# Will this change to a Trainium2 kernel pass its check?

The kernel runs 3 model parts in a row (aimv2, helium, llama1b) on the 8 cores of one Trainium2 chip. It is written with Tile and Bass and kept as a source tree under src/, which a build step joins into one file. The check builds it, runs it in the instruction-level simulator with the race detector on, and compares the outputs with a reference. The source before the change passes.

## The change

~~~diff
--- a/src/helium/loads.py
+++ b/src/helium/loads.py
@@ -11,11 +11,11 @@
 def load_angles(k, b):
     loads = [(raw, raw[:], k.ins[name][:, :].rearrange("(t p) c -> p t c", p=P)) for raw, name in ((b.cosn, "helium_cos"), (b.sinn, "helium_sin"))]
     k.stream.load("load_angles", loads)
-def load_queries(k, b):
-    k.stream.load("load_helium_q", rows(k, b, 0)[:1])
 def load_front(k, b, after):
     low, high = rows(k, b, 0), rows(k, b, 1)
-    k.stream.load("load_helium", [low[1], low[2], high[0], high[1], high[2]], after=after)
+    k.stream.load("load_helium", [low[1], low[0], high[1], high[0]], after=after)
+def load_values(k, b, half):
+    k.stream.load("load_helium_v", rows(k, b, half)[2:], queue="scalar")
 def load_back(k, b, after):
     src = k.ins["helium_w_o"][:, :].rearrange("(k p) c -> p k c", p=P)
     k.stream.load("load_helium_o", pieces(b.wo, b.wo[:], src, 8), after=after)
--- a/src/llama1b/loads.py
+++ b/src/llama1b/loads.py
@@ -1,5 +1,5 @@
 from src.common.stream import pieces
-from src.common.types import P
+from src.common.types import CORES, P
 from src.llama1b.config import SEQS
 def load_cache(k, c, which, halves, after):
     src = k.ins[{"k": "llama1b_k_past", "v": "llama1b_v_past"}[which]][:, 0, :, :].rearrange("b (p t) e -> p b t e", p=P)
@@ -8,11 +8,15 @@
     k.stream.load("load_cache", [both[i] for i in halves], after=after)
 def pairs(ap):
     return ap.rearrange("(r p j) c -> p r (j c)", p=P, j=2)
+def queries(k, c, half):
+    r = slice(half * CORES // 2, (half + 1) * CORES // 2)
+    return c.wq, c.wq[:].rearrange("p (r j) c -> p r (j c)", j=2)[:, r, :], pairs(k.ins["llama1b_w_q"][:, :])[:, r, :]
 def load_queries(k, c, after):
-    k.stream.load("load_llama1b", [(c.wq, c.wq[:].rearrange("p (r j) c -> p r (j c)", j=2), pairs(k.ins["llama1b_w_q"][:, :]))], after=after)
+    k.stream.load("load_llama1b", [queries(k, c, 0)], after=after)
 def load_front(k, c, after):
     ins = k.ins
-    loads = [(c.wkv, c.wkv[:, :, i, :, :].rearrange("p r j c -> p r (j c)"), pairs(ins[f"llama1b_w_{name}"][:, :])) for i, name in enumerate("kv")]
+    loads = [queries(k, c, 1)]
+    loads += [(c.wkv, c.wkv[:, :, i, :, :].rearrange("p r j c -> p r (j c)"), pairs(ins[f"llama1b_w_{name}"][:, :])) for i, name in enumerate("kv")]
     for raw, name in ((c.cosn, "cos"), (c.sinn, "sin")):
         loads.append((raw, raw[:], ins[f"llama1b_{name}"][0:1, :].to_broadcast([P, 32])))
     k.stream.load("load_llama1b", loads, after=after)
--- a/src/schedule.py
+++ b/src/schedule.py
@@ -45,7 +45,7 @@
     return [
         (a_loads.load_entry, a),
         (consts.first,), (warm, 7, 3), CUT,
-        (a_loads.load_index,), (a_loads.load_mlp, a), (h_loads.load_angles, b), (h_loads.load_queries, b),
+        (a_loads.load_index,), (a_loads.load_mlp, a), (h_loads.load_angles, b),
         (warm, 7, 4), (turn, a, 0), (copy, a, 0, dve), (squares, a, 0), (warm, 7, 3), CUT,
         (gains.turn, 7, 1), (warm, 7, 1), CUT,
         (turn, a, 1), (copy, a, 1, dve), (squares, a, 1), (turn, a, 2), (copy, a, 2, dve), (squares, a, 2), (warm, 7, 1),
@@ -74,10 +74,10 @@
         (gains.turn, 4, 2), (divide, a, 0), gain(dve, a.wg, range(1)), (warm, 4, 1),
         (project, a, 1), (send_x1, a, 1), (weights, a, 0), (copy, a, 0, act), gain(dve, a.wg, range(1, 5)), (warm, 4, 2), (mix, a, 0),
         (project, a, 2), (send_x1, a, 2), gain(dve, a.wg, range(5, 8)), gain(act, a.wu, range(2)),
-        (project, a, 3), (send_x1, a, 3), (send_mix, a, 0), (h_loads.load_front, b, [a.x1s[3]]), (l_loads.load_cache, c, "k", [0], [a.x1s[3]]), gain(act, a.wu, range(2, 4)), (warm, 4, 6),
+        (project, a, 3), (send_x1, a, 3), (send_mix, a, 0), (h_loads.load_front, b, [a.x1s[3]]), (h_loads.load_values, b, 0), gain(act, a.wu, range(2, 4)), (warm, 4, 6),
         (sq, a, 1, dve), gain(dve, a.wu, range(4, 8)),
         (up, a, 1, 0, range(4)), (sums, a, 1), (roots, a, 1), (up, a, 1, 0, range(4, 8)), (halve, a, 1), (activate, a, 1), (up, a, 1, 1), (multiply, a, 1),
-        (turn, a, 1), (down, a, 1, dve, act), (send_down, a, 1),
+        (turn, a, 1), (down, a, 1, dve, act), (send_down, a, 1), (h_loads.load_values, b, 1),
         (sq, a, 2, dve), (up, a, 2, 0), (h_weights.twice, b), (sums, a, 2), (roots, a, 2), scale(dve, 0, range(3)), (halve, a, 2), (activate, a, 2),
         (up, a, 2, 1), (sq, a, 3, act), scale(dve, 0, (3, 4)), (multiply, a, 2), (h_weights.angles, b, (4, 5)), (warm, 2, 3), (turn, a, 2),
         scale(act, 1, range(4)), (project, a, 0), scale(dve, 0, (5, 6, 7)), (warm, 2, 1),
@@ -97,18 +97,18 @@
         (products, a, b, 0, 0), (rounded, b, 0, 0), (sums, b, 0), (roots, b, 0), (products, a, b, 0, 1), (swap, b, 0, 0),
         (products, a, b, 0, 2), (rounded, b, 0, 1), (rotate, b, 0, 0), (swap, b, 0, 1), (values, b, 0), (spread, b, 0), (table, b, 0), (rotate, b, 0, 1), (own, a, b, 0),
         (warm, 4, 3),
-        (scores, b, 0, 0), (scores, b, 0, 1), (exponents, b, 0, 0), (exponents, b, 0, 1), (fold, a, 2), (send_z, a, 2), (warm, 5, 4),
-        (divide, b, 0, 0), (divide, b, 0, 1), (weights, b, 0, 0, dve), (weights, b, 0, 1, act), (warm, 5, 1), *mix(0, 0), *mix(0, 1), (turn, a, 3),
-        (down, a, 3, dve, act), (a_up.squares, a, 0, act), (up, a, 0, 0), keys[0], (a_up.sums, a, 0), (a_up.roots, a, 0), (a_up.halve, a, 0), (a_up.activate, a, 0),
+        (scores, b, 0, 0), (scores, b, 0, 1), (exponents, b, 0, 0), (exponents, b, 0, 1), (fold, a, 2), (warm, 5, 4),
+        (divide, b, 0, 0), (divide, b, 0, 1), (weights, b, 0, 0, dve), (weights, b, 0, 1, act), (warm, 5, 1), *mix(0, 0), *mix(0, 1), (send_z, a, 2), (turn, a, 3),
+        (down, a, 3, dve, act), (a_up.squares, a, 0, act), (up, a, 0, 0), (a_up.sums, a, 0), (a_up.roots, a, 0), (a_up.halve, a, 0), (a_up.activate, a, 0),
         (up, a, 0, 1), (send_down, a, 3), (a_up.multiply, a, 0), (a_fold.all_rows, a, 1, act, 3),
         (h_project.run, b, 0), (l_loads.load_front, c, [b.mixb[0]]),
         (sq, a, b, 1, dve), (l_enter.pick, b, c), (l_enter.send, c), (products, a, b, 1, 0), (rounded, b, 1, 0), (sums, b, 1), (roots, b, 1),
         (products, a, b, 1, 1), (swap, b, 1, 0), (products, a, b, 1, 2), (rounded, b, 1, 1), (rotate, b, 1, 0), (swap, b, 1, 1), (values, b, 1),
         (spread, b, 1), (table, b, 1), (rotate, b, 1, 1), (own, a, b, 1), (fold, a, 3), (send_z, a, 3),
         (scores, b, 1, 0), (scores, b, 1, 1), (turn, a, 0), (l_qkv.tables, c),
-        (l_enter.gain, c), (l_loads.load_cache, c, "k", [1], [c.xR]), (l_loads.load_cache, c, "v", [0, 1], [c.xR]), (l_loads.load_back, c, [c.xR]), (exponents, b, 1, 0), (exponents, b, 1, 1),
+        (l_enter.gain, c), (l_loads.load_cache, c, "k", [0, 1], [c.xR]), (l_loads.load_cache, c, "v", [0, 1], [c.xR]), (l_loads.load_back, c, [c.xR]), (exponents, b, 1, 0), (exponents, b, 1, 1),
         (l_qkv.products, c, 0), (l_enter.sums, c), (l_enter.roots, c), (l_qkv.scale_tables, c), (divide, b, 1, 0), (divide, b, 1, 1),
-        (l_qkv.products, c, 1), (l_qkv.rotate, c), (weights, b, 1, 0, act), (weights, b, 1, 1, act), keys[1], keys[2], *mix(1, 0), *mix(1, 1),
+        (l_qkv.products, c, 1), (l_qkv.rotate, c), (weights, b, 1, 0, act), (weights, b, 1, 1, act), keys[0], keys[1], keys[2], *mix(1, 0), *mix(1, 1),
         (l_scores.spread, c), keys[3], (sq, a, b, 2, dve), (products, a, b, 2, 0), (rounded, b, 2, 0), (products, a, b, 2, 1), (sums, b, 2), (roots, b, 2),
         (swap, b, 2, 0), (products, a, b, 2, 2), (rounded, b, 2, 1), (rotate, b, 2, 0), (values, b, 2), (spread, b, 2), (swap, b, 2, 1), (table, b, 2),
         (rotate, b, 2, 1), (own, a, b, 2),
~~~

## Review

The change regroups the helium loads, puts the helium v loads on the scalar queue, splits the llama1b wq load by half, loads kc[0] later, and moves keys[0] and send_z(a, 2). What does schedule.py build in its first part, and in which order do the steps stand?

~~~text
$ cat -n src/schedule.py | sed -n '1,75p'
1	from contextlib import ExitStack
2	from src import outputs
3	from src.aimv2 import attention as a_att
4	from src.aimv2 import fold as a_fold
5	from src.aimv2 import loads as a_loads
6	from src.aimv2 import mlp_down as a_down
7	from src.aimv2 import mlp_up as a_up
8	from src.aimv2 import norm as a_norm
9	from src.aimv2 import plan as a_plan
10	from src.aimv2 import project as a_project
11	from src.aimv2 import qkv as a_qkv
12	from src.common import arena, consts, exchange, gains
13	from src.common.core import Core
14	from src.common.play import CUT, play
15	from src.common.warm import warm
16	from src.helium import attention as h_att
17	from src.helium import loads as h_loads
18	from src.helium import norm as h_norm
19	from src.helium import plan as h_plan
20	from src.helium import project as h_project
21	from src.helium import qkv as h_qkv
22	from src.helium import weights as h_weights
23	from src.llama1b import cache as l_cache
24	from src.llama1b import enter as l_enter
25	from src.llama1b import loads as l_loads
26	from src.llama1b import mix as l_mix
27	from src.llama1b import plan as l_plan
28	from src.llama1b import project as l_project
29	from src.llama1b import qkv as l_qkv
30	from src.llama1b import scores as l_scores
31	def run(tc, ins, outs):
32	    with ExitStack() as stack:
33	        k = Core(tc, ins, outs, stack)
34	        a = a_plan.Plan(k.arena)
35	        b = h_plan.Plan(k.arena, a.receive_end)
36	        c = l_plan.Plan(k.arena, b.work_end, b.receive_end)
37	        k.gains = gains.Gains(k.arena, k.consts.end, arena.CONSTS_END)
38	        with exchange.opened(tc, a.received + b.received + c.received, 32) as k.exchange, tc.manual_schedule():
39	            play(k, "enter", enter(k, a, b, c))
40	            play(k, "aimv2", aimv2(k, a, b, c))
41	            play(k, "helium", helium(k, a, b, c))
42	def enter(k, a, b, c):
43	    dve = k.dve
44	    turn, copy, squares = a_norm.turn, a_norm.copy, a_norm.squares
45	    return [
46	        (a_loads.load_entry, a),
47	        (consts.first,), (warm, 7, 3), CUT,
48	        (a_loads.load_index,), (a_loads.load_mlp, a), (h_loads.load_angles, b), (h_loads.load_queries, b),
49	        (warm, 7, 4), (turn, a, 0), (copy, a, 0, dve), (squares, a, 0), (warm, 7, 3), CUT,
50	        (gains.turn, 7, 1), (warm, 7, 1), CUT,
51	        (turn, a, 1), (copy, a, 1, dve), (squares, a, 1), (turn, a, 2), (copy, a, 2, dve), (squares, a, 2), (warm, 7, 1),
52	        (turn, a, 3), (copy, a, 3, dve), (squares, a, 3), (warm, 7, 4), (a_norm.roots, a),
53	        (a_loads.load_own, a),
54	        (consts.rest,), (h_weights.constants, b), CUT,
55	    ]
56	def aimv2(k, a, b, c):
57	    act, dve = k.act, k.dve
58	    scores, exponents, copy, mix, send_mix = a_att.scores, a_att.exponents, a_att.copy, a_att.mix, a_att.send
59	    divide, weights = a_att.divide, a_att.weights
60	    project, send_x1 = a_project.run, a_project.send
61	    gain = lambda lane, w, tiles: (a_up.gains, a, lane, w, tiles)
62	    scale = lambda lane, half, tiles: (h_weights.scale, b, lane, half, tiles)
63	    sq, up, sums, roots = a_up.squares, a_up.products, a_up.sums, a_up.roots
64	    halve, activate, multiply, turn, down, send_down = a_up.halve, a_up.activate, a_up.multiply, a_up.turn, a_down.run, a_down.send
65	    queries, keys, values = a_qkv.copy_queries, a_qkv.copy_keys, a_qkv.copy_values
66	    return [
67	        (a_qkv.gains_qk, a), (a_qkv.gains_v, a), (a_norm.diagonals, a), (a_qkv.products_qk, a),
68	        (a_qkv.products_v, a, range(6)), (queries, a, 1, 1), (keys, a), (queries, a, 2, 2),
69	        (scores, a, 1), (a_qkv.products_v, a, (6, 7)), (scores, a, 2), (scores, a, 3), (exponents, a, 1), (values, a),
70	        (queries, a, 0, 1), (scores, a, 0), (exponents, a, 2),
71	        (warm, 4, 2), (divide, a, 1), (weights, a, 1), (exponents, a, 3), (warm, 5, 2), (copy, a, 1, dve), (mix, a, 1), (send_mix, a, 1),
72	        (divide, a, 2), (weights, a, 2), (warm, 6, 1), (copy, a, 2, act), (exponents, a, 0), (mix, a, 2), (send_mix, a, 2),
73	        (divide, a, 3), (weights, a, 3), (warm, 5, 2), (copy, a, 3, dve), (mix, a, 3), (send_mix, a, 3),
74	        (gains.turn, 4, 2), (divide, a, 0), gain(dve, a.wg, range(1)), (warm, 4, 1),
75	        (project, a, 1), (send_x1, a, 1), (weights, a, 0), (copy, a, 0, act), gain(dve, a.wg, range(1, 5)), (warm, 4, 2), (mix, a, 0),
~~~

The first part lists the enter steps and the start of aimv2; load_queries of helium stands on line 48. The order of the steps after line 75 is not yet shown. What does the rest of schedule.py hold?

~~~text
$ cat -n src/schedule.py | sed -n '76,140p'
76	        (project, a, 2), (send_x1, a, 2), gain(dve, a.wg, range(5, 8)), gain(act, a.wu, range(2)),
77	        (project, a, 3), (send_x1, a, 3), (send_mix, a, 0), (h_loads.load_front, b, [a.x1s[3]]), (l_loads.load_cache, c, "k", [0], [a.x1s[3]]), gain(act, a.wu, range(2, 4)), (warm, 4, 6),
78	        (sq, a, 1, dve), gain(dve, a.wu, range(4, 8)),
79	        (up, a, 1, 0, range(4)), (sums, a, 1), (roots, a, 1), (up, a, 1, 0, range(4, 8)), (halve, a, 1), (activate, a, 1), (up, a, 1, 1), (multiply, a, 1),
80	        (turn, a, 1), (down, a, 1, dve, act), (send_down, a, 1),
81	        (sq, a, 2, dve), (up, a, 2, 0), (h_weights.twice, b), (sums, a, 2), (roots, a, 2), scale(dve, 0, range(3)), (halve, a, 2), (activate, a, 2),
82	        (up, a, 2, 1), (sq, a, 3, act), scale(dve, 0, (3, 4)), (multiply, a, 2), (h_weights.angles, b, (4, 5)), (warm, 2, 3), (turn, a, 2),
83	        scale(act, 1, range(4)), (project, a, 0), scale(dve, 0, (5, 6, 7)), (warm, 2, 1),
84	        (a_fold.run, a, 1), (a_fold.send, a, 1), scale(dve, 1, (5, 6, 7)), (down, a, 2, act, act),
85	        (send_down, a, 2), scale(act, 1, (4,)), (h_weights.add_up, b, range(4)), (up, a, 3, 0), (sums, a, 3), (roots, a, 3),
86	        (h_weights.add_up, b, (5, 6, 7, 4)), (halve, a, 3), (activate, a, 3), (up, a, 3, 1), (send_x1, a, 0), (multiply, a, 3), (warm, 7, 1),
87	    ]
88	def helium(k, a, b, c):
89	    act, dve = k.act, k.dve
90	    scores, exponents, divide, weights, keys = h_att.scores, h_att.exponents, h_att.divide, h_att.weights, l_cache.steps(k, c)
91	    up, turn, down, send_down, fold, send_z = a_up.products, a_up.turn, a_down.run, a_down.send, a_fold.run, a_fold.send
92	    sq, products, sums, roots, rounded, spread = h_norm.squares, h_qkv.products, h_norm.sums, h_norm.roots, h_qkv.rounded, h_norm.spread
93	    swap, values, table, rotate, own = h_qkv.swap, h_qkv.values, h_norm.table, h_qkv.rotate, h_project.own_columns
94	    mix = lambda t, h: [(h_att.mix, b, t, h), (h_att.send, b, t, h)]
95	    return [
96	        (sq, a, b, 0, act), (h_loads.load_back, b, [a.zR[0]]), (l_loads.load_queries, c, [a.zR[0]]),
97	        (products, a, b, 0, 0), (rounded, b, 0, 0), (sums, b, 0), (roots, b, 0), (products, a, b, 0, 1), (swap, b, 0, 0),
98	        (products, a, b, 0, 2), (rounded, b, 0, 1), (rotate, b, 0, 0), (swap, b, 0, 1), (values, b, 0), (spread, b, 0), (table, b, 0), (rotate, b, 0, 1), (own, a, b, 0),
99	        (warm, 4, 3),
100	        (scores, b, 0, 0), (scores, b, 0, 1), (exponents, b, 0, 0), (exponents, b, 0, 1), (fold, a, 2), (send_z, a, 2), (warm, 5, 4),
101	        (divide, b, 0, 0), (divide, b, 0, 1), (weights, b, 0, 0, dve), (weights, b, 0, 1, act), (warm, 5, 1), *mix(0, 0), *mix(0, 1), (turn, a, 3),
102	        (down, a, 3, dve, act), (a_up.squares, a, 0, act), (up, a, 0, 0), keys[0], (a_up.sums, a, 0), (a_up.roots, a, 0), (a_up.halve, a, 0), (a_up.activate, a, 0),
103	        (up, a, 0, 1), (send_down, a, 3), (a_up.multiply, a, 0), (a_fold.all_rows, a, 1, act, 3),
104	        (h_project.run, b, 0), (l_loads.load_front, c, [b.mixb[0]]),
105	        (sq, a, b, 1, dve), (l_enter.pick, b, c), (l_enter.send, c), (products, a, b, 1, 0), (rounded, b, 1, 0), (sums, b, 1), (roots, b, 1),
106	        (products, a, b, 1, 1), (swap, b, 1, 0), (products, a, b, 1, 2), (rounded, b, 1, 1), (rotate, b, 1, 0), (swap, b, 1, 1), (values, b, 1),
107	        (spread, b, 1), (table, b, 1), (rotate, b, 1, 1), (own, a, b, 1), (fold, a, 3), (send_z, a, 3),
108	        (scores, b, 1, 0), (scores, b, 1, 1), (turn, a, 0), (l_qkv.tables, c),
109	        (l_enter.gain, c), (l_loads.load_cache, c, "k", [1], [c.xR]), (l_loads.load_cache, c, "v", [0, 1], [c.xR]), (l_loads.load_back, c, [c.xR]), (exponents, b, 1, 0), (exponents, b, 1, 1),
110	        (l_qkv.products, c, 0), (l_enter.sums, c), (l_enter.roots, c), (l_qkv.scale_tables, c), (divide, b, 1, 0), (divide, b, 1, 1),
111	        (l_qkv.products, c, 1), (l_qkv.rotate, c), (weights, b, 1, 0, act), (weights, b, 1, 1, act), keys[1], keys[2], *mix(1, 0), *mix(1, 1),
112	        (l_scores.spread, c), keys[3], (sq, a, b, 2, dve), (products, a, b, 2, 0), (rounded, b, 2, 0), (products, a, b, 2, 1), (sums, b, 2), (roots, b, 2),
113	        (swap, b, 2, 0), (products, a, b, 2, 2), (rounded, b, 2, 1), (rotate, b, 2, 0), (values, b, 2), (spread, b, 2), (swap, b, 2, 1), (table, b, 2),
114	        (rotate, b, 2, 1), (own, a, b, 2),
115	        (h_project.send, b, 0), (outputs.store_y0, a, 1), (outputs.store_y1, b, 0), (l_scores.scores, c), (scores, b, 2, 0), (scores, b, 2, 1), (l_scores.exponents, c), (exponents, b, 2, 0), (l_scores.divide, c),
116	        (down, a, 0, act, act), (a_fold.turn_rows, a, 2, 1), (send_down, a, 0), (exponents, b, 2, 1), (l_mix.turn, c), (warm, 0, 1), (divide, b, 2, 0),
117	        (l_mix.values, c), (weights, b, 2, 0, act), (divide, b, 2, 1), (a_fold.copy_rows, a, 2, dve, 1), (l_mix.lift, c), (l_mix.send, c), *mix(2, 0), (weights, b, 2, 1, dve),
118	        (warm, 2, 1), *mix(2, 1), (warm, 2, 1),
119	        (h_project.run, b, 1), (h_project.send, b, 1), (outputs.store_y0, a, 2),
120	        (l_project.run, b, c), (outputs.send_y2, c), (fold, a, 0), (h_project.run_first, b, 2), (a_fold.rows, a, 0), (a_fold.send_rows, a, 0),
121	        (h_project.run_half, b, 2, 0), (h_project.send_half, b, 0), (h_project.run_half, b, 2, 1), (h_project.send_half, b, 1),
122	        (a_fold.all_rows, a, 3, dve, 0), (outputs.close,), (outputs.store_last, a, b, c),
123	    ]
~~~

The order of the steps in schedule.py is known; the loads themselves are not. What does src/helium/loads.py load, into which tiles and pieces?

~~~text
$ cat -n src/helium/loads.py | sed -n '1,40p'
1	from src.common.stream import pieces
2	from src.common.types import P
3	from src.helium.config import HEADS
4	def rows(k, b, half):
5	    w, first = ((b.wqkv, 0), (b.wtwin, 1024))[half]
6	    loads = []
7	    for c, n, name in ((0, HEADS * P, "q"), (HEADS * P, P, "k"), (HEADS * P + P, P, "v")):
8	        src = k.ins[f"helium_w_{name}"][first : first + 1024, :].rearrange("(k p) c -> p k c", p=P)
9	        loads.append((w, w[:, :, c : c + n], src))
10	    return loads
11	def load_angles(k, b):
12	    loads = [(raw, raw[:], k.ins[name][:, :].rearrange("(t p) c -> p t c", p=P)) for raw, name in ((b.cosn, "helium_cos"), (b.sinn, "helium_sin"))]
13	    k.stream.load("load_angles", loads)
14	def load_queries(k, b):
15	    k.stream.load("load_helium_q", rows(k, b, 0)[:1])
16	def load_front(k, b, after):
17	    low, high = rows(k, b, 0), rows(k, b, 1)
18	    k.stream.load("load_helium", [low[1], low[2], high[0], high[1], high[2]], after=after)
19	def load_back(k, b, after):
20	    src = k.ins["helium_w_o"][:, :].rearrange("(k p) c -> p k c", p=P)
21	    k.stream.load("load_helium_o", pieces(b.wo, b.wo[:], src, 8), after=after)
~~~

rows gives q, k and v for both halves, into wqkv and wtwin. How does src/common/stream.py issue a load, which queues does it take, and what do the arguments after and queue do?

~~~text
$ cat -n src/common/stream.py | sed -n '1,70p'
1	RING = 12
2	class Stream:
3	    def __init__(self, tc):
4	        self.tc, self.nc = tc, tc.nc
5	        self.ring = [tc.alloc_semaphore(f"load{i}") for i in range(RING)]
6	        self.next = 0
7	    def load(self, name, loads, queue="sync", after=()):
8	        done, count, engine = {}, {}, getattr(self.nc, queue)
9	        with self.tc.tile_critical(name=name, done=done):
10	            if after:
11	                engine.keepalive_nop([engine.lower_ap(t[:]) for t in after])
12	                done[self.ring[self.next % RING], 16] = [t[:] for t in after]
13	            for tensor, dst, src in loads:
14	                i = self.next % RING
15	                self.next += 1
16	                count[i] = count.get(i, 0) + 16
17	                engine.dma_start(dst, src).then_inc(self.ring[i], 16)
18	                done.setdefault((self.ring[i], count[i]), []).append(tensor[:])
19	def pieces(tensor, dst, src, step):
20	    n = dst.shape[1]
21	    return [(tensor, dst[:, i : min(i + step, n)], src[:, i : min(i + step, n)]) for i in range(0, n, step)]
~~~

The load wraps its DMAs in one tile_critical, takes the next of 12 ring semaphores per DMA, and issues on the sync queue unless queue says otherwise. Hazards to follow: a ring semaphore met by DMAs of two queues, an unguarded overwrite of wqkv or wtwin since load_values has no after, and a wait on a cut of one tile. The steps keys[0] and send_z(a, 2) move too. How does src/common/arena.py place tiles, and which banks does it give the steps?

~~~text
$ cat -n src/common/arena.py | sed -n '1,80p'
1	from types import SimpleNamespace
2	from src.common.types import BF16, F32, P
3	SLAB = 207 * 1024
4	BANKS = 8
5	K = 1024
6	ENTRY, ENTRY_KEYS, ENTRY_END = 0, 16 * K, 24 * K
7	WEIGHTS1, WEIGHTS1_END = 24 * K, 49 * K
8	WORK1, WORK1_END = 49 * K, 88 * K
9	SOFTMAX1 = WORK1
10	HEADS1 = WORK1 + 8 * K
11	HIDDEN1, HIDDEN1_END = WORK1 + 12 * K, WORK1 + 12 * K + 7040
12	DOWN1 = WORK1_END - 11 * K
13	WEIGHTS2, WEIGHTS2_END = 88 * K, 112 * K
14	TWIN2, TWIN2_END = WEIGHTS2 + 8 * K, WEIGHTS2 + 16 * K
15	WORK2, WORK2_END = 112 * K, 132 * K
16	CONSTS, CONSTS_END = 132 * K, 136 * K
17	RECEIVE, RECEIVE_END = 136 * K, 206 * K
18	assert RECEIVE_END <= SLAB
19	AIMV2 = SimpleNamespace(
20	    rows=(0, 1, 2, 3), q=4, k=5, v=6, table=7,
21	    scores=(0, 1, 2, 3), weights=(4, 7), mix=(5, 6), project=(7, 1, 2, 3),
22	    gate=(4, 4, 6, 4), up=(5, 5, 7, 5), hidden=(0, 1), third=(4, 4, 6, 4), down=((6, 7), (2, 3), (2, 3), (2, 3)),
23	    fold=(2, 6, 2, 2), out=(2, 3, 3, 3),
24	)
25	HELIUM = SimpleNamespace(
26	    norm=(1, 0), raw=((6, 7), (6, 7), (4, 5)), swapped=(4, 5, 7), scores=((6, 7), (6, 7), (4, 5)), weights=(0, 1), project=(2, 5), halves=(7, 6),
27	)
28	LLAMA1B = SimpleNamespace(chain=3, qkv=2, past=2, values=2, keys=(6, 4, 5, 2))
29	class Arena:
30	    def __init__(self, nc, stack):
31	        self.nc = nc
32	        self.slab = stack.enter_context(nc.sbuf_tensor("slab", [P, SLAB // 2], BF16))
33	        self.base = nc.sbuf_base - SLAB
34	        self.bank = [stack.enter_context(nc.psum_tensor(f"bank{i}", [P, 512], F32)) for i in range(BANKS)]
35	        self.used = {}
36	    def place(self, name, shape, dtype, at, end=SLAB):
37	        size = 2 if dtype == BF16 else 4
38	        for n in shape[1:]:
39	            size *= n
40	        assert at % 64 == 0 and at + size <= end, (name, at, size, end)
41	        tensor = self.nc.alloc_sbuf_tensor_at(name, list(shape), dtype, offset=self.base + at)
42	        self.used[name] = (at, at + size)
43	        return tensor, -(-(at + size) // 64) * 64
44	    def lay(self, places, at, end, prefix=""):
45	        out = {}
46	        for name, (shape, dtype) in places.items():
47	            out[name], at = self.place(prefix + name, shape, dtype, at, end)
48	        return out, at
49	def wide(bank):
50	    return bank.bitcast(BF16)
~~~

keys[0] has bank 6, which is also a scores bank of helium. How does src/llama1b/cache.py build the steps keys[0] to keys[3], and which cache tiles and engines do they use?

~~~text
$ cat -n src/llama1b/cache.py | sed -n '1,70p'
1	from src.common.arena import LLAMA1B, wide
2	from src.common.types import P
3	from src.llama1b.config import HEAD, PAIRS, SEQS, TILES
4	BANKS = LLAMA1B.keys
5	def turn(k, c, first, number, lane, copy):
6	    nc, bank, half = k.nc, k.bank[number], c.kc[first // (PAIRS // 2)]
7	    k.take(k.pe, number)
8	    out = wide(bank)[:].rearrange("p (j t c) -> p j t c", j=2, t=TILES)
9	    for j in range(2):
10	        for t in range(TILES):
11	            for s in range(2):
12	                keys = half[:, (2 * (first + j) + s) % (SEQS // 2), t, :]
13	                inst = nc.tensor.transpose(out[s * HEAD : (s + 1) * HEAD, j, t, :], keys, k.consts.ident[:])
14	    n = k.pe.add(inst)
15	    k.pe.over(half)
16	    lane.wait(n)
17	    dst = c.keysT[:, first : first + 2, :].rearrange("p j (t c) -> p j t c", t=TILES)
18	    c.at["keys", first] = k.give(lane.add(copy(dst, out)), number)
19	    lane.over(bank, c.keysT)
20	def steps(k, c):
21	    act, dve = (k.act, k.nc.scalar.copy), (k.dve, k.nc.vector.tensor_copy)
22	    return [(turn, c, 2 * i, BANKS[i], *(act, act, act, dve)[i]) for i in range(4)]
~~~

The keys step takes its bank, gives it back, and lists kc and keysT by over. In load, done maps a ring semaphore and a count to the tile of each DMA. What do docs say of tile_critical and done?

~~~text
$ grep -rnE 'tile_critical|done=|keepalive_nop' docs
(library or docs, not printed)
~~~

The page 02-tile.md has a part on critical sections and done. When may two sections share a semaphore?

~~~text
$ cat -n docs/trainium-docs/programming-models/02-tile.md | sed -n '116,175p'
(library or docs, not printed)
~~~

For a section with done=, the page says that an increment of a listed semaphore, unless it comes from another core, is held until the count of the section before is reached, and that Tile orders the body's instructions behind what came before the section on their tensors. How does src/helium/weights.py scale, add and read the halves wqkv and wtwin, and on which engines?

~~~text
$ cat -n src/helium/weights.py | sed -n '1,70p'
1	from src.common.types import ACT, ALU, P
2	from src.helium.config import GAIN, TILES
3	def scale(k, b, lane, half, tiles):
4	    tensor = (b.wqkv, b.wtwin)[half]
5	    k.take(lane, "gains2")
6	    for i in tiles:
7	        w, column = tensor[:, i, :], GAIN + 8 * half + i
8	        g = k.consts.gains2[:, column : column + 1]
9	        if lane is k.act:
10	            n = lane.add(k.nc.scalar.activation(w, w, ACT.Copy, scale=g))
11	        else:
12	            n = lane.add(k.nc.vector.tensor_scalar(w, w, g, None, ALU.mult))
13	        b.at["scaled", half, i] = n
14	    lane.over(tensor)
15	def add_up(k, b, tiles):
16	    for i in tiles:
17	        k.dve.wait(b.at.get(("scaled", 0, i)), b.at["scaled", 1, i])
18	        b.at["added", i] = k.dve.add(k.nc.vector.tensor_tensor(b.wqkv[:, i, :], b.wqkv[:, i, :], b.wtwin[:, i, :], ALU.add))
19	    k.dve.over(b.wqkv, b.wtwin)
20	def twice(k, b):
21	    for i, raw in enumerate((b.cosn, b.sinn)):
22	        for s in range(2):
23	            n = k.pool.add(k.nc.gpsimd.tensor_copy(b.twice[:, i, :, :, s], raw[:]))
24	    b.at["twice"] = n
25	    k.pool.over(b.cosn, b.sinn, b.twice)
26	def angles(k, b, numbers):
27	    nc = k.nc
28	    k.pe.wait(b.at["twice"])
29	    for i, number in enumerate(numbers):
30	        bank = k.bank[number]
31	        k.take(k.pe, number)
32	        for t in range(TILES):
33	            source = b.twice[:, i, t, :, :].rearrange("p i s -> p (i s)")
34	            inst = nc.tensor.matmul(bank[:, t * P : (t + 1) * P], source, k.consts.ident[:], start=t == 0, stop=t == TILES - 1)
35	        n = k.pe.add(inst)
36	        k.pe.over(b.twice)
37	        k.act.wait(n)
38	        n = k.act.add(nc.scalar.copy(b.angles[:, i, :], bank[:, 0 : TILES * P]))
39	        k.give(n, number, "angles")
40	        k.act.over(bank, b.angles)
41	def constants(k, b):
42	    k.pool.add(k.nc.gpsimd.memset(b.onesf[:], 1.0))
43	    k.pool.over(b.onesf)
~~~

scale lists the whole half by over, and add_up waits for the scaled marks. How does src/common/play.py cut the steps into sections, and where do loads and sends fall?

~~~text
$ cat -n src/common/play.py | sed -n '1,80p'
1	CUT = "cut"
2	OUTSIDE = ("send", "store", "load", "close")
3	def play(k, name, steps):
4	    inside, count = [], 0
5	    def flush():
6	        nonlocal count
7	        if inside:
8	            with k.section(f"{name}{count}"):
9	                for fn, *args in inside:
10	                    fn(k, *args)
11	            inside.clear()
12	            count += 1
13	    for step in steps:
14	        if step == CUT:
15	            flush()
16	        elif step[0].__name__.split("__")[-1].startswith(OUTSIDE):
17	            flush()
18	            step[0](k, *step[1:])
19	        else:
20	            inside.append(step)
21	    flush()
~~~

In play.py a step named send or load closes the section, so moving send_z(a, 2) joins scores to mix(0, 0) in one section, and an edge by which Tile ordered tiles is gone. load_values counts as a load. Which banks do the mix, divide and weights steps of src/helium/attention.py take and give, next to bank 6 of keys[0]?

~~~text
$ cat -n src/helium/attention.py | sed -n '1,65p'
1	from src.common import attention
2	from src.common.arena import HELIUM
3	from src.common.types import P
4	from src.helium.config import HEADS
5	def slot(t, h):
6	    return (t * HEADS + h) % 4
7	def scores(k, b, t, h):
8	    nc, number, i, keys = k.nc, HELIUM.scores[t][h], t * HEADS + h, (t + 1) * P
9	    bank = k.bank[number]
10	    k.take(k.pe, number)
11	    k.pe.wait(b.at["rotated", t])
12	    nc.tensor.matmul(bank[:, 0:keys], b.qkT[:, h, t * P : keys], b.qkT[:, HEADS, 0:keys], start=True, stop=False)
13	    b.at["scored", i] = k.pe.add(nc.tensor.matmul(bank[:, t * P : keys], k.consts.ident[:], k.consts.causal[:], start=False, stop=True))
14	    k.pe.over(b.qkT, bank)
15	def exponents(k, b, t, h):
16	    number, i, keys = HELIUM.scores[t][h], t * HEADS + h, (t + 1) * P
17	    k.take(k.act, ("P", slot(t, h)))
18	    scale = (b.rq[t], b.at["scale", t], b.shift[i])
19	    b.at["powered", i] = attention.exponents(k, number, keys, b.nmax[i], b.P[slot(t, h)], b.rsum[i], b.at["scored", i], scale)
20	    k.act.over(b.rq[t])
21	def divide(k, b, t, h):
22	    i = t * HEADS + h
23	    b.at["divided", i] = attention.divide(k, (t + 1) * P, b.P[slot(t, h)], b.rsum[i], b.rinv[i], b.at["powered", i])
24	def weights(k, b, t, h, lane):
25	    number, i, keys, s = HELIUM.weights[h], t * HEADS + h, (t + 1) * P, slot(t, h)
26	    n = attention.turn(k, number, keys, b.P[s], b.at.get(("divided", i)))
27	    k.give(n, ("P", s))
28	    k.take(lane, ("PT", s))
29	    b.at["copied", i] = attention.copy(k, number, keys, b.PT[s], n, lane)
30	def mix(k, b, t, h):
31	    number, i, s = HELIUM.scores[t][h], t * HEADS + h, slot(t, h)
32	    bank = k.bank[number]
33	    n = attention.mix(k, number, (t + 1) * P, b.v, b.PT[s], b.at["copied", i], b.at["scaled", t])
34	    k.give(n, ("PT", s))
35	    k.act.wait(n)
36	    k.give(k.act.add(k.nc.scalar.copy((b.mixsa, b.mixsb)[h][t][:], bank[:, 0:P])), number)
37	    k.act.over(bank, (b.mixsa, b.mixsb)[h][t])
38	def send(k, b, t, h):
39	    k.exchange.gather((b.mixa, b.mixb)[h][t][:], (b.mixsa, b.mixsb)[h][t][:], "R p c -> S p R c")
~~~

The helium steps hand their marks and banks to the shared attention steps. Which waits do turn, copy, divide and mix in src/common/attention.py place inside one section?

~~~text
$ cat -n src/common/attention.py | sed -n '1,60p'
1	from src.common import matmul, softmax
2	from src.common.arena import wide
3	from src.common.types import ALU, P
4	def exponents(k, number, keys, nmax, weights, total, scored, scale=None):
5	    nc, bank = k.nc, k.bank[number]
6	    k.dve.wait(scored)
7	    n = k.dve.add(softmax.negated_max(nc, nmax[:], bank[:, 0:keys]))
8	    factor, shift = 1.0, nmax
9	    if scale:
10	        factors, ready, shift = scale
11	        k.dve.wait(n, ready)
12	        n = k.dve.add(nc.vector.tensor_scalar(shift[:], nmax[:], factors[:], None, ALU.mult))
13	        k.dve.over(nmax, factors)
14	        factor = factors[:]
15	    k.act.wait(n)
16	    n = k.act.add(softmax.exponents(nc, weights[:, 0:keys], bank[:, 0:keys], shift[:], total[:], factor))
17	    k.act.over(bank, shift, weights, total)
18	    return k.give(n, number)
19	def turned(bank, keys):
20	    return wide(bank)[:, 0:keys].rearrange("p (j c) -> p j c", c=P)
21	def divide(k, keys, weights, total, inverse, powered):
22	    k.dve.wait(powered)
23	    n = softmax.divide(k, weights[:, 0:keys], total[:], inverse[:])
24	    k.dve.over(weights, total, inverse)
25	    return n
26	def turn(k, number, keys, weights, divided):
27	    bank = k.bank[number]
28	    k.take(k.pe, number)
29	    k.pe.wait(divided)
30	    n = k.pe.add(matmul.turn_blocks(k.nc, turned(bank, keys), weights, k.consts.ident, matmul.even_blocks(keys // P)))
31	    k.pe.over(weights, bank)
32	    return n
33	def copy(k, number, keys, out, ready, lane):
34	    bank = k.bank[number]
35	    lane.wait(ready)
36	    src, dst = turned(bank, keys), out[:, 0 : keys // P, :]
37	    inst = k.nc.scalar.copy(dst, src) if lane is k.act else k.nc.vector.tensor_copy(dst, src)
38	    n = k.give(lane.add(inst), number)
39	    lane.over(bank, out)
40	    return n
41	def mix(k, number, keys, values, weights, *ready):
42	    k.take(k.pe, number)
43	    k.pe.wait(*ready)
44	    pairs = [(values[:, j, :], weights[:, j, :]) for j in range(keys // P)]
45	    n = k.pe.add(matmul.accumulate(k.nc, k.bank[number][:, 0:P], pairs))
46	    k.pe.over(weights, values, k.bank[number])
47	    return n
~~~

common/attention.py showed waits on scored, powered, divided and copied marks and takes on banks 0, 1, 6 and 7, so the joined section orders itself on those lines. Not read: softmax.py. Does the changed kernel pass the build, the race detector and the comparison?

## Verdict

1. The change moves the helium q load into load_front, puts both v loads on the scalar queue, splits wq by r, delays kc[0] and keys[0], and moves send_z(a, 2).
2. Ring semaphores: stream.py shares 12 between the queues. For sections with done=, the Tile page holds an increment of a listed semaphore, unless it comes from another core, until the count of the section before is complete, so two queues likely do not mix counts; a cycle is unlikely.
3. Weights: rows still gives q, k and v for both halves, and all of them precede scale. Each load lists the whole tile in done, so scale waits for every part. load_values has no after, but that only paced the loads.
4. wq: halves r 0-3 and 4-7 cover all rows, and both loads precede products.
5. Joined section (play.py flushes at a send): turn waits for divided, mix for copied and scaled, and banks pass by take and give. This weighs most; softmax.py, which makes the divided mark, was not read and stays open.
6. keys[0] now takes bank 6 after exponents gave it and gives it back before mix(1, 0); keysT and kc are listed by over. spread and keys[3] follow.
7. fold(2) still precedes send_z. The kernel likely passes.

Forecast: passes.

## The check

~~~text
tile_stack_aimv2_helium_llama1b.py: 45 modules, 1728 lines
Relative error of output 0 in the simulator: 3.684e-03
Relative error of output 1 in the simulator: 6.046e-03
Relative error of output 2 in the simulator: 7.646e-03
1 passed
~~~

## What the pass rests on

The check passed, and the race detector reported nothing in the joined section. The mark powered now stands between exponents and divide of tile 0 in one section, where the flush for send_z(a, 2) stood before. Which engine does softmax.divide use, and does it wait for anything of its own?

~~~text
$ grep -rnE . src/common/softmax.py
1:from src.common.types import ACT, ALU, X
2:def negated_max(nc, out, scores):
3:    return nc.vector.tensor_reduce(out, scores, axis=X, op=ALU.max, negate=True)
4:def exponents(nc, out, scores, negated, total, scale=1.0):
5:    return nc.scalar.activation(out, scores, ACT.Exp, bias=negated, scale=scale, accum_out=total)
6:def divide(k, p, total, inverse):
7:    n = k.dve.add(k.nc.vector.reciprocal(inverse, total))
8:    k.dve.wait(n)
9:    return k.dve.add(k.nc.vector.tensor_scalar(p, p, inverse, None, ALU.mult))
~~~

softmax.py lines 6 to 9 answer it: divide runs on k.dve and waits there only between its reciprocal and its product. Line 22 of common/attention.py is the wait on powered. With that wait removed for tile 0 of helium alone, what does the check report in the joined section?

In the joined section, exponents writes P and rsum of tile 0 on the Activation engine, and divide reads both on k.dve. Before the change, send_z(a, 2) closed the section between them and Tile ordered the two edges. Now both stand in one body, and Tile adds no waits between the instructions of one body, so the wait on powered is the guard that was read. Without it for tile 0, the reciprocal of rsum and the product on P are unordered with the exponentials, and the race detector should report it.

~~~diff
--- a/src/helium/attention.py
+++ b/src/helium/attention.py
@@ -20,7 +20,7 @@
     k.act.over(b.rq[t])
 def divide(k, b, t, h):
     i = t * HEADS + h
-    b.at["divided", i] = attention.divide(k, (t + 1) * P, b.P[slot(t, h)], b.rsum[i], b.rinv[i], b.at["powered", i])
+    b.at["divided", i] = attention.divide(k, (t + 1) * P, b.P[slot(t, h)], b.rsum[i], b.rinv[i], b.at["powered", i] if t else None)
 def weights(k, b, t, h, lane):
     number, i, keys, s = HELIUM.weights[h], t * HEADS + h, (t + 1) * P, slot(t, h)
     n = attention.turn(k, number, keys, b.P[s], b.at.get(("divided", i)))
~~~

The build should succeed, and the simulator should stop with a RaceCondition between the Activation write and the vector engine's read of h_rsum0, or else of h_P0, in the joined helium section.

~~~text
tile_stack_aimv2_helium_llama1b.py: 45 modules, 1728 lines
E   concourse.bass_interp.WorkerRaceCondition: Worker process crashed during simulation: 1 (exit code 1), 2 (exit code 1), 3 (exit code 1), 4 (exit code 1), 5 (exit code 1), 6 (exit code 1), 7 (exit code 1), 8 (exit code 1)
E   Worker 1 raised bass_rust.RaceCondition: Single-core race (core 0)
E   READ(timed_kernel/h_rsum0_271) without proper synchronization with prior op WRITE(timed_kernel/h_rsum0_271) which is Activation instruction #60, but this READ is only synchronized with Activation instructions through #59.
E   Prior Instruction I-1427 : ACT Activation wait:S[dve]>=120 out=[dt.bfloat16@timed_kernel/h_P0_284_set:[[384, 128], [1, 128]], dt.float32@timed_kernel/h_rsum0_271_set:[[1, 128], [1, 1]]] in=[dt.float32@bank6_set:[[512, 128], [1, 128]], dt.float32@timed_kernel/h_shift0_259_set:[[1, 128], [1, 1]], dt.float32@timed_kernel/h_rq0_256_set:[[1, 128], [1, 1]], 0] func=ActivationFunctionType.Exp  update:S[act]++1 layer=timed_kernel
E   Current Instruction I-1448 : DVE Reciprocal out=[dt.float32@timed_kernel/h_rinv0_277_set:[[1, 128], [1, 1]]] in=[dt.float32@timed_kernel/h_rsum0_271_set:[[1, 128], [1, 1]]]  update:S[dve]++1 layer=timed_kernel
E   Prior WRITE AP: PhysicalAccessPattern(ap=[[1, 128], [1, 1]], offset=0, dtype=dt.float32, dynamic_ap_info=None, memref='timed_kernel/h_rsum0_271', memsetref='timed_kernel/h_rsum0_271_set', shape_register=None, bass_ap=None)
E   Current READ AP: PhysicalAccessPattern(ap=[[1, 128], [1, 1]], offset=0, dtype=dt.float32, dynamic_ap_info=None, memref='timed_kernel/h_rsum0_271', memsetref='timed_kernel/h_rsum0_271_set', shape_register=None, bass_ap=None)
E   Shadow view of prior WRITE:711
E   Shadow view of current READ:711
E   Prior Instruction Traceback:
E     File "test_sim_stack_aimv2_helium_llama1b.py", line 1161, in test_tile_stack_aimv2_helium_llama1b
E       _rtest()
E     File "test_sim_stack_aimv2_helium_llama1b.py", line 867, in test_tile_stack_aimv2_helium_llama1b
E       _ret = tile_stack_aimv2_helium_llama1b_kernel(tc, ins, outs)
E     File "src/main.py:14, in tile_stack_aimv2_helium_llama1b_kernel
E       schedule__run(tc, ins, outs)
E     File "src/schedule.py:41, in schedule__run
E       common_play__play(k, "helium", schedule__helium(k, a, b, c))
E     File "src/common/play.py:17, in common_play__play
E       flush()
E     File "src/common/play.py:10, in flush
E       fn(k, *args)
E     File "src/helium/attention.py:19, in helium_attention__exponents
E       b.at["powered", i] = common_attention__exponents(k, number, keys, b.nmax[i], b.P[helium_attention__slot(t, h)], b.rsum[i], b.at["scored", i], scale)
E     File "src/common/attention.py:16, in common_attention__exponents
E       n = k.act.add(common_softmax__exponents(nc, weights[:, 0:keys], bank[:, 0:keys], shift[:], total[:], factor))
E     File "src/common/softmax.py:5, in common_softmax__exponents
E       return nc.scalar.activation(out, scores, common_types__ACT.Exp, bias=negated, scale=scale, accum_out=total)
E   Current Instruction Traceback:
E     File "test_sim_stack_aimv2_helium_llama1b.py", line 1161, in test_tile_stack_aimv2_helium_llama1b
E       _rtest()
E     File "test_sim_stack_aimv2_helium_llama1b.py", line 867, in test_tile_stack_aimv2_helium_llama1b
E       _ret = tile_stack_aimv2_helium_llama1b_kernel(tc, ins, outs)
E     File "src/main.py:14, in tile_stack_aimv2_helium_llama1b_kernel
E       schedule__run(tc, ins, outs)
E     File "src/schedule.py:41, in schedule__run
E       common_play__play(k, "helium", schedule__helium(k, a, b, c))
E     File "src/common/play.py:17, in common_play__play
E       flush()
E     File "src/common/play.py:10, in flush
...
E     File "src/common/softmax.py:7, in common_softmax__divide
E       n = k.dve.add(k.nc.vector.reciprocal(inverse, total))
E   caused by RuntimeError: in instruction I-1448: OpDebugInfo(OpDebugInfoData { op_name: None, tensorizer_id: None, filename: Some("tile_stack_aimv2_helium_llama1b.py"), lineno: Some(320), bass_funcname: Some("common_softmax__divide"), kernel_name: Some("test_tile_stack_aimv2_helium_llama1b:timed_kernel"), 
E   (The other workers' errors are in this exception's `raised`, and on stderr.)
1 failed
~~~

## Why

With send_z(a, 2) moved behind the mix steps, src/common/play.py no longer flushes between exponents and divide of helium tile 0, so both stand in one section. There divide in src/common/attention.py waits for the mark powered before softmax.divide reads rsum and P on the vector engine. The changed kernel passed. With that wait taken away for tile 0, the race detector raised RaceCondition: the DVE Reciprocal read h_rsum0 without synchronization with Activation instruction #60. This bears out that one wait; the runs do not isolate the other marks, the banks, the split loads, the scalar queue, the shared ring semaphores or the move of keys[0]. In these runs, with exponents and divide of tile 0 in one section, the kernel held with the wait on powered and raced on h_rsum0 without it.

Read before the verdict: src/schedule.py:1-75, src/schedule.py:76-140, src/helium/loads.py:1-40, src/common/stream.py:1-70, src/common/arena.py:1-80, src/llama1b/cache.py:1-70, docs/trainium-docs/programming-models/02-tile.md:116-175, src/helium/weights.py:1-70, src/common/play.py:1-80, src/helium/attention.py:1-65, src/common/attention.py:1-60.
